# Will this change to a Trainium2 kernel pass its check?

The kernel runs 3 model parts in a row (whispe, codegen350, persimmon) on the 8 cores of one Trainium2 chip. It is written with Tile and Bass and kept as a source tree under src/, which a build step joins into one file. The check builds it, runs it in the instruction-level simulator with the race detector on, and compares the outputs with a reference. The source before the change passes.

## The change

~~~diff
--- a/src/codegen350/qkv.py
+++ b/src/codegen350/qkv.py
@@ -33,8 +33,8 @@
 def rotate(K, b):
     S, m = K.sem, K.mem
     if b == 0:
-        K.pool.wait_ge(S.colv, 2)
-        K.dve.wait_ge(S.colv, 2)
+        K.pool.wait_ge(S.colv, 3)
+        K.dve.wait_ge(S.colv, 3)
     else:
         K.pe.wait_ge(S.r1, 2)
         K.pool.wait_ge(S.aug, AUG0 + 4)
--- a/src/codegen350/tables.py
+++ b/src/codegen350/tables.py
@@ -1,13 +1,12 @@
 from src.codegen350.config import AUG0
 from src.common.kit import BF
-from src.common.stream import landed
-from src.whispe.config import load
+from src.common.vectors import LANDED
 def widen(K):
     S, m = K.sem, K.mem
     K.pool.wait_ge(S.aug, AUG0)
-    for x, (raw, name) in enumerate(((m.rcos, "rcos"), (m.rsin, "rsin"))):
+    K.pool.wait_ge(S.small, LANDED)
+    for x, raw in enumerate((m.rcos, m.rsin)):
         K.pool.memset(m.wide[:, x], 1.0 - x).then_inc(S.t2, 1)
-        K.pool.wait_ge(*landed(K, load(name)))
         K.pool.wait_ge(S.t2, x + 1)
         for h in range(2):
             for e in range(2):
--- a/src/common/arena.py
+++ b/src/common/arena.py
@@ -48,7 +48,7 @@
     ("y", [128, 5, 256], BF), ("y3", [128, 4, 128], BF),
 )
 E1, _ = lay(E["mixg"][2], ("bcol", [128, 16, 32], BF), ("bup3", [128, 8], F32))
-PRELUDE = ("s16", "s32", "veca")
+PRELUDE = ("s16", "s32")
 assert A3["wd3"][2] + 6 * 4096 <= A["wq1"][2]
 assert END_A3 <= END_A and END_B2 <= END_B and END_E <= TOP, (END_A3 - END_A, END_B2 - END_B, END_E - TOP)
 class Arena:
--- a/src/common/consts.py
+++ b/src/common/consts.py
@@ -28,32 +28,13 @@
         rows = rows_of(a)
         unit = m.ident[rows, 32 * a : 32 * a + 4][0:4].unsqueeze(2).broadcast_to([4, 4, 32])
         nc.gpsimd.tensor_copy(out=m.spread[rows][0:4].rearrange("p (j t) -> p j t", j=4), in_=unit)
-def vectors(K):
-    nc, m, ins = K.nc, K.mem, K.ins
-    w = lambda n: ins["whispe_" + n]
-    load = lambda dst, src: nc.scalar.dma_start(out=dst, in_=src)
+def first_vectors(K):
+    nc, m, w = K.nc, K.mem, lambda n: K.ins["whispe_" + n]
     for at, n in ((0, "g_a"), (4, "b_a")):
-        load(m.veca[at : at + 4, :], w(n).rearrange("(j c) -> j c", j=4))
-    load(m.veca[8:9, 0:128], row(w("b_q")))
-    load(m.veca[8:9, 128:256], row(w("b_k")))
-    load(m.bv1[:], row(w("b_v")))
-    for a, n in enumerate(("whispe_g_m", "whispe_b_m", "codegen350_g_a", "codegen350_b_a")):
-        load(m.vecq[rows_of(a)][0:4], ins[n].rearrange("(j c) -> j c", j=4))
-    at = 0
-    for n in ("whispe_b_up", "codegen350_b_up", "persimmon_b_up", "persimmon_g_m", "persimmon_b_m"):
-        src = ins[n].rearrange("(r c) -> r c", c=256)
-        load(m.vecb[at : at + src.shape[0]], src)
-        at += src.shape[0]
-    load(m.bo1[:], row(w("b_o")))
-    load(m.bd12[0:1], row(w("b_down")))
-    load(m.bd12[32:33], row(ins["codegen350_b_down"]))
-def first_columns(K):
-    nc, m = K.nc, K.mem
-    out = K.mem.bank(7).bitcast(BF)
-    for v in range(4):
-        part = m.veca[:, v:256:2] if v < 2 else m.veca[:, 128 * (v - 2) : 128 * (v - 1)]
-        nc.tensor.transpose(out[:, 32 * v : 32 * v + 9], part, m.ident[0:9, 0:9])
-    nc.vector.tensor_copy(out=m.cola[:], in_=out[:, 0:128].rearrange("p (v r) -> p v r", v=4)[:, :, 0:9])
+        nc.scalar.dma_start(out=m.veca[at : at + 4, :], in_=w(n).rearrange("(j c) -> j c", j=4))
+    nc.scalar.dma_start(out=m.veca[8:9, 0:128], in_=row(w("b_q")))
+    nc.scalar.dma_start(out=m.veca[8:9, 128:256], in_=row(w("b_k")))
+    nc.scalar.dma_start(out=m.bv1[:], in_=row(w("b_v")))
 def warm(K, n, bank):
     for _ in range(n):
         K.pe.matmul(K.mem.bank(bank)[:, 0:128], lhsT=K.mem.ident[:], rhs=K.mem.ident[:], start=True, stop=True)
--- a/src/common/sems.py
+++ b/src/common/sems.py
@@ -7,7 +7,7 @@
     dv cmb cmo vr pw hq tq hs
     up ge dn ea ev
     fo yq
-    col colv tab tp4 tq4
+    small col colv tab tp4 tq4
     rq sw t2 r1 rr vt vtt ve
     sq fa fu bc br be bs bu
     f3 y3
--- a/src/common/vectors.py
+++ b/src/common/vectors.py
@@ -1,4 +1,31 @@
-from src.common.kit import BF, rows_of
+from src.common.kit import BF, row, rows_of
+LANDED = 14 * 16
+def small_loads(K):
+    m, ins = K.mem, K.ins
+    quads = ("whispe_g_m", "whispe_b_m", "codegen350_g_a", "codegen350_b_a")
+    loads = [(m.vecq[rows_of(a)][0:4], ins[n].rearrange("(j c) -> j c", j=4)) for a, n in enumerate(quads)]
+    at = 0
+    for n in ("whispe_b_up", "codegen350_b_up", "persimmon_b_up", "persimmon_g_m", "persimmon_b_m"):
+        src = ins[n].rearrange("(r c) -> r c", c=256)
+        loads.append((m.vecb[at : at + src.shape[0]], src))
+        at += src.shape[0]
+    loads += [(m.bo1[:], row(ins["whispe_b_o"])), (m.bd12[0:1], row(ins["whispe_b_down"])), (m.bd12[32:33], row(ins["codegen350_b_down"]))]
+    loads += [(t[:], ins["codegen350_" + n].rearrange("(i p) f -> p i f", p=128)) for t, n in ((m.rcos, "cos"), (m.rsin, "sin"))]
+    for dst, src in loads:
+        K.sp.dma_start(out=dst, in_=src).then_inc(K.sem.small, 16)
+def columns(K, raw, n):
+    out = K.mem.bank(7).bitcast(BF)
+    for v in range(4):
+        part = raw[:, v:256:2] if v < 2 else raw[:, 128 * (v - 2) : 128 * (v - 1)]
+        ins = K.pe.transpose(out[:, 32 * v : 32 * v + n], part, K.mem.ident[0:n, 0:n])
+    ins.then_inc(K.sem.col, 1)
+    return out[:, 0:128].rearrange("p (v r) -> p v r", v=4)[:, :, 0:n]
+def first_columns(K):
+    src = columns(K, K.mem.veca, 9)
+    def keep():
+        K.dve.wait_ge(K.sem.col, 1)
+        K.dve.tensor_copy(out=K.mem.cola[:], in_=src).then_inc(K.sem.colv, 1)
+    return keep
 def quad_tables(K):
     S, m = K.sem, K.mem
     K.pe.wait_ge(S.mx, 12)
@@ -8,12 +35,8 @@
         K.act.wait_ge(S.tp4, a + 2)
         K.act.copy(out=m.tableq[:, a : a + 2, :], in_=m.bank(a, 2).rearrange("p (a c) -> p a c", a=2)[:, :, 0:256]).then_inc(S.tq4, 1)
 def later_vectors(K):
-    S, m = K.sem, K.mem
-    out = m.bank(7).bitcast(BF)
-    for v in range(4):
-        part = m.vecb[:, v:256:2] if v < 2 else m.vecb[:, 128 * (v - 2) : 128 * (v - 1)]
-        ins = K.pe.transpose(out[:, 32 * v : 32 * v + 24], part, m.ident[0:24, 0:24])
-    ins.then_inc(S.col, 1)
-    K.dve.wait_ge(S.col, 1)
-    K.dve.tensor_copy(out=m.colb[:], in_=out[:, 0:128].rearrange("p (v r) -> p v r", v=4)[:, :, 0:24]).then_inc(S.colv, 1)
+    K.pe.wait_ge(K.sem.small, LANDED)
+    src = columns(K, K.mem.vecb, 24)
+    K.dve.wait_ge(K.sem.col, 2)
+    K.dve.tensor_copy(out=K.mem.colb[:], in_=src).then_inc(K.sem.colv, 1)
 
--- a/src/schedule.py
+++ b/src/schedule.py
@@ -1,7 +1,7 @@
 from src.codegen350 import config as second
 from src.codegen350 import loads as second_loads
 from src.codegen350 import order as codegen350
-from src.common import consts, quadnorm, stream
+from src.common import consts, quadnorm, stream, vectors
 from src.common.exchange import SENT
 from src.common.outputs import landed_rows, store
 from src.persimmon import config as third
@@ -12,13 +12,16 @@
 from src.whispe import loads as first_loads
 from src.whispe import order as whispe
 def prelude(K):
-    consts.vectors(K)
+    consts.first_vectors(K)
     consts.units(K)
     consts.masks(K)
-    consts.first_columns(K)
 def weights(K):
     stream.stream(K, 0, first_loads.first_loads(K))
-    stream.stream(K, first.load("wo0"), first_loads.loads(K))
+    whispe_weights = first_loads.loads(K)
+    stream.stream(K, first.load("wo0"), whispe_weights[:2])
+    vectors.small_loads(K)
+    stream.stream(K, first.load("wo2"), whispe_weights[2:])
+    stream.stream(K, first.load("xq0"), first_loads.own_tokens(K))
     stream.stream(K, second.load("wq"), second_loads.loads(K))
     stream.stream(K, third.load("wu0"), third_loads.loads(K))
     K.sp.wait_ge(*quadnorm.arrived(K, 5))
--- a/src/whispe/config.py
+++ b/src/whispe/config.py
@@ -2,7 +2,7 @@
 NAME = "whispe_"
 BLOCKS, TILES, CHUNKS = 3, 6, 8
 HEADS = Attention(keys=768, causal=False, piece0={0: 0, 1: 6, 2: 12}, score_banks=(0, 2), mix_bank=6)
-LOADS = "x0 x1 wq x2 x3 wk wv x4 x5 wo0 wo1 wo2 wo3 xq0 xq1 xq2 xq3 wu0 wu1 wd0 wd1 rcos rsin".split()
+LOADS = "x0 x1 wq x2 x3 wk wv x4 x5 wo0 wo1 wo2 wo3 wu0 wu1 wd0 wd1 xq0 xq1 xq2 xq3".split()
 def load(name):
     return LOADS.index(name)
 
--- a/src/whispe/ffn.py
+++ b/src/whispe/ffn.py
@@ -8,7 +8,7 @@
         if b == 0:
             K.pe.wait_ge(*landed(K, load("wu0")))
             K.pe.wait_ge(*landed(K, load("wu1")))
-            K.act.wait_ge(K.sem.colv, 1)
+            K.act.wait_ge(K.sem.colv, 2)
     ffn.up(K, 4 * b + m, m, K.mem.wu1, CHUNKS, lambda c: quadnorm.gathered(K, b, c))
     if m % 2:
         if (b, m) == (2, 1):
--- a/src/whispe/loads.py
+++ b/src/whispe/loads.py
@@ -8,14 +8,14 @@
     return [x(0), x(1), head(m.wq1, "w_q"), x(2), x(3), head(m.wk1, "w_k"), head(m.wv1, "w_v"), x(4), x(5)]
 def loads(K):
     m, w = K.mem, lambda n: K.ins["whispe_" + n]
-    pid = K.sp.partition_id()
-    mine = w("x").rearrange("(b s t) n -> s t b n", b=3, s=8)[bass.ds(pid, 1)].rearrange("o t b n -> (o t) b n")
     wo, wu, wd = w("w_o").rearrange("(s p) n -> p s n", s=8), by_chunk(w("w_up")), w("w_down").rearrange("(k p) n -> p k n", p=128)
     return [
         *[(m.wo1[:, s : s + 2], wo[:, s : s + 2]) for s in range(0, 8, 2)],
-        *[(m.xq[rows_of(j)], mine[:, :, quarter(j)]) for j in range(4)],
         *[(chunked(m.wu1[:])[:, j : j + 2], wu[:, j : j + 2]) for j in (0, 2)],
         *[(m.wd1[:, k : k + 2], wd[:, k : k + 2]) for k in (0, 2)],
-        *[(t[:], K.ins["codegen350_" + n].rearrange("(i p) f -> p i f", p=128)) for t, n in ((m.rcos, "cos"), (m.rsin, "sin"))],
     ]
+def own_tokens(K):
+    pid = K.sp.partition_id()
+    mine = K.ins["whispe_x"].rearrange("(b s t) n -> s t b n", b=3, s=8)[bass.ds(pid, 1)].rearrange("o t b n -> (o t) b n")
+    return [(K.mem.xq[rows_of(j)], mine[:, :, quarter(j)]) for j in range(4)]
 
--- a/src/whispe/norm_in.py
+++ b/src/whispe/norm_in.py
@@ -34,6 +34,7 @@
 def gain(K, b):
     S, m = K.sem, K.mem
     engines = (K.act,) if b < 2 else (K.act, K.dve)
+    K.act.wait_ge(S.colv, 1)
     for eng in engines:
         eng.wait_ge(S.tr, 2 * b + 2)
     for c in range(8):
--- a/src/whispe/order.py
+++ b/src/whispe/order.py
@@ -6,11 +6,13 @@
 from src.whispe.config import HEADS
 def heads(K):
     K.act.preload_act_table_set("exp_and_others")
+    keep_columns = vectors.first_columns(K)
     consts.warm(K, 44, 6)
     stats(K, 0)
     for i in (0, 1):
         norm_in.normalize(K, i)
         norm_in.turn(K, i)
+    keep_columns()
     consts.warm(K, 12, 6)
     stats(K, 1)
     norm_in.gain(K, 0)
@@ -58,7 +60,7 @@
                 scores.score_half(K, HEADS, r, r, T)
             if (b, k) in ((0, 5), (1, 3)):
                 if b == 0:
-                    K.pe.wait_ge(K.sem.colv, 1)
+                    K.pe.wait_ge(K.sem.colv, 2)
                 scores.maxima_row(K, HEADS, b + 1, b + 1, bank=7)
             if (b, k) == (2, 2):
                 oproj.turn(K, 0)
--- a/src/whispe/qkv.py
+++ b/src/whispe/qkv.py
@@ -23,6 +23,8 @@
 def project_v(K, b):
     S, m = K.sem, K.mem
     K.pe.wait_ge(*landed(K, load("wv")))
+    if b == 1:
+        K.pe.wait_ge(S.colv, 1)
     for T in range(2):
         out, at = bank_v(K, b)[:, 128 * T : 128 * T + 128], 256 * b + 128 * T
         K.pe.matmul(out, lhsT=m.ones[0:1, 0:128], rhs=m.bv1[:], start=True, stop=False)
~~~

## Review

The diff drops veca from PRELUDE in src/common/arena.py, moves first_columns from src/common/consts.py to src/common/vectors.py with semaphore waits, and adds the count small. This look, from those names, asks where PRELUDE, veca, cola, vecq, vecb, bv1, bank 7, col and colv are placed, raised and awaited in src.

~~~text
$ grep -rnE 'PRELUDE|veca|cola\b|vecb|vecq|bv1|S\.colv?\b|sem\.colv?\b|bank\(7|bank=7|first_columns|later_vectors|quad_tables|widen\(' src
src/schedule.py:18:    consts.first_columns(K)
src/common/arena.py:15:    ("bv1", [1, 128], BF), ("bo1", [1, 1024], BF),
src/common/arena.py:37:    ("veca", [9, 256], BF), ("vecb", [24, 256], BF), ("cola", [128, 4, 9], F32), ("colb", [128, 4, 24], F32),
src/common/arena.py:39:    ("vecq", [128, 256], BF), ("spread", [128, 128], BF), ("tableq", [128, 4, 256], BF),
src/common/arena.py:51:PRELUDE = ("s16", "s32", "veca")
src/common/arena.py:63:                if name not in PRELUDE:
src/common/consts.py:36:        load(m.veca[at : at + 4, :], w(n).rearrange("(j c) -> j c", j=4))
src/common/consts.py:37:    load(m.veca[8:9, 0:128], row(w("b_q")))
src/common/consts.py:38:    load(m.veca[8:9, 128:256], row(w("b_k")))
src/common/consts.py:39:    load(m.bv1[:], row(w("b_v")))
src/common/consts.py:41:        load(m.vecq[rows_of(a)][0:4], ins[n].rearrange("(j c) -> j c", j=4))
src/common/consts.py:45:        load(m.vecb[at : at + src.shape[0]], src)
src/common/consts.py:50:def first_columns(K):
src/common/consts.py:52:    out = K.mem.bank(7).bitcast(BF)
src/common/consts.py:54:        part = m.veca[:, v:256:2] if v < 2 else m.veca[:, 128 * (v - 2) : 128 * (v - 1)]
src/common/consts.py:56:    nc.vector.tensor_copy(out=m.cola[:], in_=out[:, 0:128].rearrange("p (v r) -> p v r", v=4)[:, :, 0:9])
src/common/vectors.py:2:def quad_tables(K):
src/common/vectors.py:6:        K.pe.matmul(m.bank(a)[:, 0:256], lhsT=m.spread[rows_of(a)][0:4], rhs=m.vecq[rows_of(a)][0:4], start=True, stop=True).then_inc(S.tp4, 1)
src/common/vectors.py:10:def later_vectors(K):
src/common/vectors.py:12:    out = m.bank(7).bitcast(BF)
src/common/vectors.py:14:        part = m.vecb[:, v:256:2] if v < 2 else m.vecb[:, 128 * (v - 2) : 128 * (v - 1)]
src/common/vectors.py:16:    ins.then_inc(S.col, 1)
src/common/vectors.py:17:    K.dve.wait_ge(S.col, 1)
src/common/vectors.py:18:    K.dve.tensor_copy(out=m.colb[:], in_=out[:, 0:128].rearrange("p (v r) -> p v r", v=4)[:, :, 0:24]).then_inc(S.colv, 1)
src/common/quadnorm.py:5:    return K.mem.bank(7 if q in (0, 2) else 6)
src/whispe/norm_in.py:41:        g, bias = m.cola[:, u, j : j + 1], m.cola[:, u, 4 + j : 5 + j]
src/whispe/order.py:41:    vectors.later_vectors(K)
src/whispe/order.py:61:                    K.pe.wait_ge(K.sem.colv, 1)
src/whispe/order.py:62:                scores.maxima_row(K, HEADS, b + 1, b + 1, bank=7)
src/whispe/order.py:69:            vectors.quad_tables(K)
src/whispe/order.py:103:    tables.widen(K)
src/whispe/ffn.py:11:            K.act.wait_ge(K.sem.colv, 1)
src/whispe/qkv.py:28:        K.pe.matmul(out, lhsT=m.ones[0:1, 0:128], rhs=m.bv1[:], start=True, stop=False)
src/whispe/qkv.py:39:    bias = m.cola[:, 2 + x, 8:9]
src/persimmon/fuse.py:40:    S, m, out = K.sem, K.mem, K.mem.bank(7)[:, 0:8]
src/codegen350/config.py:6:HEADS = Attention(keys=512, causal=True, piece0={3: 18, 4: 22}, score_banks=(2, 3), mix_bank=7)
src/codegen350/tables.py:5:def widen(K):
src/codegen350/tables.py:18:    out = m.bank(7).bitcast(BF)
src/codegen350/tables.py:29:    ins.then_inc(S.colv, 1)
src/codegen350/qkv.py:36:        K.pool.wait_ge(S.colv, 2)
(41 lines in all)
~~~

The list shows the raisers of colv in vectors.py line 18 and codegen350/tables.py line 29, veca and vecb at arena.py line 37, and bank 7 written by several files. Line 63 of arena.py treats PRELUDE names apart. This look asks where veca, rcos, rsin, vecq and xq lie, who shares their bytes, and what exclusion from PRELUDE does.

~~~text
$ cat -n src/common/arena.py | sed -n '1,80p'
1	from math import prod
2	from concourse import mybir
3	from src.common.kit import BF, F32
4	BASE, TOP = 16512, 229344
5	def lay(at, *rows):
6	    plan = {}
7	    for name, shape, dtype in rows:
8	        plan[name] = (shape, dtype, at)
9	        at += (prod(shape[1:]) * (4 if dtype == F32 else 2) + 31) // 32 * 32
10	    return plan, at
11	A, END_A = lay(
12	    BASE,
13	    ("x", [128, 6, 1024], BF), ("h1", [128, 8, 768], BF),
14	    ("wq1", [128, 8, 128], BF), ("wk1", [128, 8, 128], BF), ("wv1", [128, 8, 128], BF),
15	    ("bv1", [1, 128], BF), ("bo1", [1, 1024], BF),
16	)
17	A2, _ = lay(BASE, ("tmp3", [128, 2, 1024], BF), ("wide", [128, 2, 4, 128], BF))
18	A3, END_A3 = lay(BASE, ("wd3", [128, 8, 2048], BF))
19	B, END_B = lay(END_A, ("wo1", [128, 8, 1024], BF), ("wu1", [128, 8, 512], BF), ("wd1", [128, 4, 1024], BF))
20	B2, END_B2 = lay(
21	    END_A,
22	    ("w3", [128, 8, 1024], BF),
23	    ("turn_q", [128, 2, 256], BF), ("turn_1", [128, 2, 256], F32), ("turn_2", [128, 2, 256], F32), ("turn_v", [128, 256], BF),
24	    ("relu3", [128, 4, 256], F32), ("bd3", [1, 2048], BF), ("brow", [128, 1024], BF),
25	)
26	C, END_C = lay(
27	    END_B,
28	    ("wq2", [128, 8, 128], BF), ("wk2", [128, 8, 128], BF), ("wv2", [128, 8, 128], BF),
29	    ("wo2", [128, 1024], BF), ("wu2", [128, 8, 512], BF), ("wd2", [128, 4, 1024], BF),
30	)
31	D, END_D = lay(END_C, ("wu3", [128, 16, 1024], BF))
32	E, END_E = lay(
33	    END_D,
34	    ("ident", [128, 128], BF), ("ones", [128, 128], BF), ("sel", [128, 2, 32], BF),
35	    ("quad", [128, 4, 32], F32), ("mask_qk", [128, 128], BF), ("mask_kq", [128, 128], BF),
36	    ("swap", [128, 128], BF), ("s16", [128, 16], F32), ("s32", [128, 32], F32), ("half", [128, 1], F32),
37	    ("veca", [9, 256], BF), ("vecb", [24, 256], BF), ("cola", [128, 4, 9], F32), ("colb", [128, 4, 24], F32),
38	    ("bd12", [33, 1024], BF),
39	    ("vecq", [128, 256], BF), ("spread", [128, 128], BF), ("tableq", [128, 4, 256], BF),
40	    ("cos", [128, 512], BF), ("sin", [128, 512], BF), ("rcos", [128, 4, 16], BF), ("rsin", [128, 4, 16], BF),
41	    ("stat1", [128, 6, 2, 6], F32), ("mv1", [128, 6, 2], F32), ("rstd1", [128, 6], F32),
42	    ("qn", [128, 768], BF), ("kn", [128, 768], BF), ("qa", [128, 2, 768], BF), ("ka", [128, 2, 768], BF), ("v", [128, 6, 2, 65], BF),
43	    ("mcol", [128, 2, 4], BF), ("mpart", [128, 2, 2], BF), ("pT", [128, 4, 2, 256], BF), ("rsum", [128, 4], F32),
44	    ("mix", [128, 5, 2, 128], BF), ("mixT", [128, 2, 256], BF), ("mixg", [32, 3, 8, 128], BF), ("mixgT", [128, 2, 8, 32], BF), ("xq", [128, 3, 256], BF), ("z", [128, 3, 256], F32),
45	    ("stat", [128, 6, 6], F32), ("mv", [128, 6, 2], F32), ("var", [128, 6], F32), ("rstd", [128, 6], F32),
46	    ("cent", [128, 2, 256], F32), ("hq", [128, 2, 256], BF), ("hT", [128, 6, 256], BF),
47	    ("every", [128, 3, 8, 256], BF), ("hid", [128, 2, 4, 256], BF), ("part", [128, 2, 2, 1024], BF), ("pe", [128, 3, 2, 1024], BF),
48	    ("y", [128, 5, 256], BF), ("y3", [128, 4, 128], BF),
49	)
50	E1, _ = lay(E["mixg"][2], ("bcol", [128, 16, 32], BF), ("bup3", [128, 8], F32))
51	PRELUDE = ("s16", "s32", "veca")
52	assert A3["wd3"][2] + 6 * 4096 <= A["wq1"][2]
53	assert END_A3 <= END_A and END_B2 <= END_B and END_E <= TOP, (END_A3 - END_A, END_B2 - END_B, END_E - TOP)
54	class Arena:
55	    def __init__(self, nc, stack):
56	        stack.enter_context(nc.sbuf_tensor("arena", [128, TOP - BASE], mybir.dt.uint8))
57	        self.psum = stack.enter_context(nc.psum_tensor("banks", [128, 8 * 512], F32))
58	        self.placed = []
59	        for plan in (A, A2, A3, B, B2, C, D, E, E1):
60	            for name, (shape, dtype, at) in plan.items():
61	                t = nc.alloc_sbuf_tensor_at(name, shape, dtype, offset=at)
62	                setattr(self, name, t)
63	                if name not in PRELUDE:
64	                    self.placed.append(t)
65	    def bank(self, i, n=1):
66	        return self.psum[:, 512 * i : 512 * (i + n)]
~~~

arena.py lines 37 to 40 give veca, vecb, vecq, rcos and rsin rows of their own in plan E, and wide lies over x from line 17; lines 63 and 64 append non-PRELUDE tensors to placed. The hunk in schedule.py moves first_columns out of prelude. Where does schedule.py place the prelude and the body, and what does done list?

~~~text
$ cat -n src/schedule.py | sed -n '1,80p'
1	from src.codegen350 import config as second
2	from src.codegen350 import loads as second_loads
3	from src.codegen350 import order as codegen350
4	from src.common import consts, quadnorm, stream
5	from src.common.exchange import SENT
6	from src.common.outputs import landed_rows, store
7	from src.persimmon import config as third
8	from src.persimmon import loads as third_loads
9	from src.persimmon import order as persimmon
10	from src.persimmon.out import landed_on
11	from src.whispe import config as first
12	from src.whispe import loads as first_loads
13	from src.whispe import order as whispe
14	def prelude(K):
15	    consts.vectors(K)
16	    consts.units(K)
17	    consts.masks(K)
18	    consts.first_columns(K)
19	def weights(K):
20	    stream.stream(K, 0, first_loads.first_loads(K))
21	    stream.stream(K, first.load("wo0"), first_loads.loads(K))
22	    stream.stream(K, second.load("wq"), second_loads.loads(K))
23	    stream.stream(K, third.load("wu0"), third_loads.loads(K))
24	    K.sp.wait_ge(*quadnorm.arrived(K, 5))
25	    landed_rows(K, K.sp, (0, 1), K.sem.got0)
26	def finish(K):
27	    S = K.sem
28	    K.pool.wait_ge(S.sent, 24 * SENT)
29	    K.pool.wait_ge(S.sent_p0, 6 * SENT)
30	    K.pool.wait_ge(S.sent_p1, 4 * SENT)
31	    landed_on(K, K.dve, 1)
32	    landed_on(K, K.dve, 2)
33	    landed_on(K, K.act, 3)
34	    K.pool.nop().then_inc(S.fin, 1)
35	    K.act.nop().then_inc(S.fin, 1)
36	def layers(K):
37	    S, m = K.sem, K.mem
38	    prelude(K)
39	    done = {(S.got0, 1): [K.y0[:, :]], (S.got0b, 1): [K.y0b[:, :]], (S.got1, 1): [K.y1[:, :]], **{(S.got2[n], 1): [K.y2[n][:, :]] for n in range(4)}, (S.fin, 2): [*(t[:] for t in m.placed), m.psum[:]]}
40	    with K.tc.tile_critical(name="layers", done=done):
41	        weights(K)
42	        whispe.heads(K)
43	        whispe.rounds(K)
44	        whispe.blocks(K)
45	        codegen350.layer(K)
46	        persimmon.layer(K)
47	        finish(K)
48	    store(K)
~~~

schedule.py line 38 puts the prelude before tile_critical, which lists placed tensors and psum in done at line 39; how its entry waits work is not shown there. The hunk in order.py queues the column transposes ahead of warm and the copy after two normalizes. In what order do whispe heads and rounds run, and where is colv awaited?

~~~text
$ cat -n src/whispe/order.py | sed -n '1,80p'
1	from src.codegen350 import norm as next_norm
2	from src.codegen350 import tables
3	from src.common import consts, exchange, quadnorm, scores, softmax, vectors
4	from src.persimmon import fuse
5	from src.whispe import ffn, first_scores, norm_in, oproj, out, qkv
6	from src.whispe.config import HEADS
7	def heads(K):
8	    K.act.preload_act_table_set("exp_and_others")
9	    consts.warm(K, 44, 6)
10	    stats(K, 0)
11	    for i in (0, 1):
12	        norm_in.normalize(K, i)
13	        norm_in.turn(K, i)
14	    consts.warm(K, 12, 6)
15	    stats(K, 1)
16	    norm_in.gain(K, 0)
17	    for i in (2, 3):
18	        norm_in.normalize(K, i)
19	        norm_in.turn(K, i)
20	    stats(K, 2)
21	    qkv.project(K, 0)
22	    norm_in.gain(K, 1)
23	    keep(K, 0)
24	    for i in (4, 5):
25	        norm_in.normalize(K, i)
26	        norm_in.turn(K, i)
27	    qkv.project(K, 1)
28	    norm_in.gain(K, 2)
29	    keep(K, 1)
30	    qkv.project_qk(K, 2)
31	    first_scores.part(K, 0)
32	    qkv.project_v(K, 2)
33	    keep(K, 2)
34	    exchange.hello(K)
35	    K.pe.wait_ge(K.sem.hevv, 4)
36	    first_scores.part(K, 1)
37	    K.pe.wait_ge(K.sem.qe, 9)
38	    consts.warm(K, 12, 0)
39	    scores.maxima_row(K, HEADS, 0, 0)
40	    scores.score_half(K, HEADS, 1, 1, 0)
41	    vectors.later_vectors(K)
42	    K.pe.wait_ge(K.sem.aug, 12)
43	def stats(K, b):
44	    for i in (2 * b, 2 * b + 1):
45	        norm_in.stats(K, i)
46	def keep(K, b):
47	    for x in range(3):
48	        qkv.keep(K, b, x)
49	def rounds(K):
50	    ahead = {(0, 1): (1, 1), (0, 4): (2, 0), (1, 1): (2, 1)}
51	    for b in range(3):
52	        for k in range(6):
53	            softmax.piece(K, HEADS, b, b, k)
54	            if k >= 2:
55	                softmax.values(K, HEADS, b, b, k - 2)
56	            if (b, k) in ahead:
57	                r, T = ahead[b, k]
58	                scores.score_half(K, HEADS, r, r, T)
59	            if (b, k) in ((0, 5), (1, 3)):
60	                if b == 0:
61	                    K.pe.wait_ge(K.sem.colv, 1)
62	                scores.maxima_row(K, HEADS, b + 1, b + 1, bank=7)
63	            if (b, k) == (2, 2):
64	                oproj.turn(K, 0)
65	            if (b, k) == (2, 3):
66	                oproj.project(K, 0)
67	        softmax.values(K, HEADS, b, b, 4)
68	        if b == 2:
69	            vectors.quad_tables(K)
70	            quadnorm.combine(K, 0)
71	            oproj.finish(K, 0)
72	        softmax.values(K, HEADS, b, b, 5)
73	        if b == 0:
74	            exchange.wait_hello(K)
75	        oproj.deal_mix(K, b)
76	def blocks(K):
77	    quadnorm.turn(K, 0, 0)
78	    oproj.turn(K, 1)
79	    oproj.project(K, 1)
80	    K.pe.wait_ge(K.sem.tq4, 2)
~~~

LOADS in the diff loses rcos and rsin and moves xq after wd1. This look, from landed, load and the stream calls in the diff, asks which readers name xq, wu and wd in src.

~~~text
$ grep -rnE 'landed\(|def load|LOADS|def stream|stream\(|BEFORE|FIRST_LOAD|\bload\(|load_sem|S\.load|sem\.load|partition_id|sp\.dma_start|AUG0 ?=' src
src/schedule.py:20:    stream.stream(K, 0, first_loads.first_loads(K))
src/schedule.py:21:    stream.stream(K, first.load("wo0"), first_loads.loads(K))
src/schedule.py:22:    stream.stream(K, second.load("wq"), second_loads.loads(K))
src/schedule.py:23:    stream.stream(K, third.load("wu0"), third_loads.loads(K))
src/common/outputs.py:7:    pid = K.nc.partition_id()
src/common/outputs.py:12:            K.sp.dma_start(out=out, in_=src[:, :])
src/common/stream.py:2:def stream(K, first, loads, depth=RING):
src/common/stream.py:11:        K.sp.dma_start(out=dst, in_=src).then_inc(ring[k % RING], 16)
src/common/stream.py:12:def landed(K, k):
src/common/consts.py:36:        load(m.veca[at : at + 4, :], w(n).rearrange("(j c) -> j c", j=4))
src/common/consts.py:37:    load(m.veca[8:9, 0:128], row(w("b_q")))
src/common/consts.py:38:    load(m.veca[8:9, 128:256], row(w("b_k")))
src/common/consts.py:39:    load(m.bv1[:], row(w("b_v")))
src/common/consts.py:41:        load(m.vecq[rows_of(a)][0:4], ins[n].rearrange("(j c) -> j c", j=4))
src/common/consts.py:45:        load(m.vecb[at : at + src.shape[0]], src)
src/common/consts.py:47:    load(m.bo1[:], row(w("b_o")))
src/common/consts.py:48:    load(m.bd12[0:1], row(w("b_down")))
src/common/consts.py:49:    load(m.bd12[32:33], row(ins["codegen350_b_down"]))
src/whispe/config.py:5:LOADS = "x0 x1 wq x2 x3 wk wv x4 x5 wo0 wo1 wo2 wo3 xq0 xq1 xq2 xq3 wu0 wu1 wd0 wd1 rcos rsin".split()
src/whispe/config.py:6:def load(name):
src/whispe/config.py:7:    return LOADS.index(name)
src/whispe/norm_in.py:7:    K.dve.wait_ge(*landed(K, load(f"x{i}")))
src/whispe/ffn.py:9:            K.pe.wait_ge(*landed(K, load("wu0")))
src/whispe/ffn.py:10:            K.pe.wait_ge(*landed(K, load("wu1")))
src/whispe/ffn.py:24:        K.pe.wait_ge(*landed(K, load("wd0")))
src/whispe/ffn.py:32:            K.pe.wait_ge(*landed(K, load("wd1")))
src/whispe/loads.py:9:def loads(K):
src/whispe/loads.py:11:    pid = K.sp.partition_id()
src/whispe/qkv.py:17:        K.pe.wait_ge(*landed(K, load(name)))
src/whispe/qkv.py:25:    K.pe.wait_ge(*landed(K, load("wv")))
src/whispe/oproj.py:31:            K.dve.wait_ge(*landed(K, load(f"xq{j}")))
src/whispe/oproj.py:37:            K.pe.wait_ge(*landed(K, load(f"wo{s // 2}")))
src/persimmon/fuse.py:8:    K.act.wait_ge(*landed(K, load(f"wu{8 + c}")))
src/persimmon/fuse.py:13:    K.dve.wait_ge(*landed(K, load(f"wu{c}")))
src/persimmon/config.py:1:from src.codegen350.config import LOADS as SECOND
src/persimmon/config.py:2:from src.whispe.config import LOADS as FIRST
src/persimmon/config.py:7:LOADS = [*(f"wu{c + 8 * f}" for c in range(8) for f in range(2)), *(f"wd{k}{n}" for k in range(8) for n in range(2)), "bd"]
src/persimmon/config.py:8:def load(name):
src/persimmon/config.py:9:    return len(FIRST) + len(SECOND) + LOADS.index(name)
src/persimmon/ffn.py:33:                K.pe.wait_ge(*landed(K, load(f"wd{k}{half}")))
(58 lines in all)
~~~

config.py line 5, order.py lines 7 to 42 and the grep showed the index order and that later_vectors follows part, maxima_row and score_half; colv is awaited in order.py line 61 and ffn.py line 11. The grep for landed showed norm_in.py line 7. In norm_in.py, which banks does turn use, which engines read cola, and what do they wait for?

~~~text
$ cat -n src/whispe/norm_in.py | sed -n '1,60p'
1	from src.common.kit import ACT, ALU, BF, EPS, block
2	from src.common.stream import landed
3	from src.whispe.config import load
4	def stats(K, i):
5	    S, m = K.sem, K.mem
6	    st, mv, rstd = m.stat1[:, i], m.mv1[:, i, :], m.rstd1[:, i : i + 1]
7	    K.dve.wait_ge(*landed(K, load(f"x{i}")))
8	    for g in range(2):
9	        ins = K.dve.bn_stats(out=st[:, g, :], in_=m.x[:, i, 512 * g : 512 * g + 512])
10	    ins.then_inc(S.dv, 1)
11	    K.dve.wait_ge(S.dv, 2 * i + 1)
12	    K.dve.bn_aggr(out=mv, in_=st.rearrange("p g s -> p (g s)")).then_inc(S.dv, 1)
13	    K.dve.wait_ge(S.dv, 2 * i + 2)
14	    K.dve.tensor_scalar(out=rstd, in0=mv[:, 1:2], scalar1=EPS, scalar2=None, op0=ALU.add).then_inc(S.st, 1)
15	    K.pool.wait_ge(S.st, i + 1)
16	    K.pool.tensor_tensor(out=rstd, in0=rstd, in1=m.half[:], op=ALU.pow).then_inc(S.pw1, 1)
17	def normalize(K, i):
18	    S, m = K.sem, K.mem
19	    K.dve.wait_ge(S.pw1, i + 1)
20	    x = m.x[:, i, :]
21	    K.dve.tensor_scalar(out=x, in0=x, scalar1=m.mv1[:, i, 0:1], scalar2=m.rstd1[:, i : i + 1], op0=ALU.subtract, op1=ALU.mult).then_inc(S.nrm, 1)
22	def turned(K, b):
23	    return K.mem.bank(2 * (b % 2), 2).bitcast(BF).rearrange("p (c t) -> p c t", c=8)
24	def turn(K, i):
25	    S, m, b = K.sem, K.mem, i // 2
26	    K.pe.wait_ge(S.nrm, i + 1)
27	    if b == 2 and i % 2 == 0:
28	        K.pe.wait_ge(S.hev, 8)
29	    for c in range(8):
30	        j, u = divmod(c, 2)
31	        at = 128 * (i % 2)
32	        ins = K.pe.transpose(turned(K, b)[:, c, at : at + 128], m.x[:, i, 256 * j + u : 256 * (j + 1) : 2], m.ident[:])
33	    ins.then_inc(S.tr, 1)
34	def gain(K, b):
35	    S, m = K.sem, K.mem
36	    engines = (K.act,) if b < 2 else (K.act, K.dve)
37	    for eng in engines:
38	        eng.wait_ge(S.tr, 2 * b + 2)
39	    for c in range(8):
40	        j, u = divmod(c, 2)
41	        g, bias = m.cola[:, u, j : j + 1], m.cola[:, u, 4 + j : 5 + j]
42	        out, src = m.h1[:, c, block(b)], turned(K, b)[:, c, :]
43	        if b == 2 and c >= 4:
44	            K.dve.tensor_scalar(out=out, in0=src, scalar1=g, scalar2=bias, op0=ALU.mult, op1=ALU.add).then_inc(S.hevv, 1)
45	        else:
46	            K.act.activation(out=out, in_=src, func=ACT.Identity, scale=g, bias=bias).then_inc(S.hev, 1)
47	def wait_chunk(K, b, c):
48	    if b < 2:
49	        K.pe.wait_ge(K.sem.hev, 8 * b + c + 1)
50	    elif c >= 4:
51	        K.pe.wait_ge(K.sem.hevv, c - 3)
52	    else:
53	        K.pe.wait_ge(K.sem.hev, 16 + c + 1)
~~~

norm_in.py lines 22 to 23 put turn on banks 0 to 3, line 28 makes turn of tile 4 await eight hev by ACT gain, which now waits colv, and line 44 has DVE read cola after that chain. The qkv.py hunk adds colv before project_v block 1. Which banks do project_qk and project_v take, and does any write to bank 7 in qkv.py precede that wait?

~~~text
$ cat -n src/whispe/qkv.py | sed -n '1,60p'
1	from src.common.kit import ACT, block, halves_first, heads
2	from src.common.stream import landed
3	from src.whispe.config import load
4	from src.whispe.norm_in import wait_chunk
5	def bank_qk(K, b):
6	    return K.mem.bank(4 + b % 2)
7	def bank_v(K, b):
8	    return K.mem.bank(6 + b % 2)[:, 0:256]
9	def project(K, b):
10	    project_qk(K, b)
11	    project_v(K, b)
12	def project_qk(K, b):
13	    S, m, o = K.sem, K.mem, bank_qk(K, b)
14	    if b == 2:
15	        K.pe.wait_ge(S.qe, 3)
16	    for x, (w, name) in enumerate(((m.wq1, "wq"), (m.wk1, "wk"))):
17	        K.pe.wait_ge(*landed(K, load(name)))
18	        for c in range(8):
19	            if x == 0:
20	                wait_chunk(K, b, c)
21	            ins = K.pe.matmul(o[:, 256 * x : 256 * x + 256], lhsT=w[:, c, :], rhs=m.h1[:, c, block(b)], start=c == 0, stop=c == 7)
22	        ins.then_inc(S.q, 1)
23	def project_v(K, b):
24	    S, m = K.sem, K.mem
25	    K.pe.wait_ge(*landed(K, load("wv")))
26	    for T in range(2):
27	        out, at = bank_v(K, b)[:, 128 * T : 128 * T + 128], 256 * b + 128 * T
28	        K.pe.matmul(out, lhsT=m.ones[0:1, 0:128], rhs=m.bv1[:], start=True, stop=False)
29	        for c in range(8):
30	            ins = K.pe.matmul(out, lhsT=m.h1[:, c, at : at + 128], rhs=m.wv1[:, c, :], start=False, stop=c == 7)
31	    ins.then_inc(S.q, 1)
32	def keep(K, b, x):
33	    S, m = K.sem, K.mem
34	    K.act.wait_ge(S.q, 3 * b + max(x + 1, 2))
35	    if x == 2:
36	        K.act.copy(out=m.v[:, 2 * b : 2 * b + 2, :, 0:64], in_=bank_v(K, b).rearrange("p (T h c) -> p T h c", T=2, h=2)).then_inc(S.qe, 1)
37	        return
38	    dst, apart = ((m.qn, m.qa), (m.kn, m.ka))[x]
39	    bias = m.cola[:, 2 + x, 8:9]
40	    out = dst[:, block(b)]
41	    src = bank_qk(K, b)[:, 256 * x : 256 * x + 256]
42	    if x == 0:
43	        out, src = halves_first(out), src.rearrange("q (s T p) -> q s T p", s=8, T=2)
44	    K.act.activation(out=out, in_=src, func=ACT.Identity, bias=bias).then_inc(S.qe, 1)
45	    if b == 0:
46	        K.pool.wait_ge(S.pw1, 6)
47	    K.pool.wait_ge(S.qe, 3 * b + x + 1)
48	    for h in range(2):
49	        K.pool.tensor_copy(out=apart[0:64, h, block(b)], in_=dst[heads(h), block(b)]).then_inc(S.aug, 1)
~~~

qkv.py line 8 puts project_v block 1 on bank 7 while blocks 0 and 2 use bank 6 and line 6 puts queries on banks 4 and 5, so the new wait stands before the only bank 7 write seen there. How does stream.py pick rings, wait and limit depth, and what does landed count?

~~~text
$ grep -rnE '.*' src/common/stream.py
1:from src.common.sems import RING
2:def stream(K, first, loads, depth=RING):
3:    ring = K.sem.ring
4:    for k, (dst, src, *gates) in enumerate(loads, first):
5:        for gate in gates:
6:            K.sp.wait_ge(*gate)
7:        if k >= RING:
8:            K.sp.wait_ge(ring[k % RING], 16 * (k // RING))
9:        if k >= depth and depth < RING:
10:            K.sp.wait_ge(ring[(k - depth) % RING], 16 * ((k - depth) // RING + 1))
11:        K.sp.dma_start(out=dst, in_=src).then_inc(ring[k % RING], 16)
12:def landed(K, k):
13:    return K.sem.ring[k % RING], 16 * (k // RING + 1)
14:def by_chunk(ap):
15:    return ap.rearrange("(j p u) n -> p j u n", j=4, u=2)
16:def chunked(t):
17:    return t.rearrange("p (j u) n -> p j u n", u=2)
~~~

In stream.py SP waits for a load's gates (lines 5 to 6), for an earlier landing on the same ring slot (line 8) and, with a depth below RING, for one on another slot (line 10). The moved small loads are not issued through stream, and the diff makes PE and Pool wait for small. arena.py line 17 puts wide over x, and the hunk in tables.py replaces two rcos and rsin waits. What does tables.py do around lines 5 to 29, and which engine raises colv there?

~~~text
$ cat -n src/codegen350/tables.py | sed -n '1,40p'
1	from src.codegen350.config import AUG0
2	from src.common.kit import BF
3	from src.common.stream import landed
4	from src.whispe.config import load
5	def widen(K):
6	    S, m = K.sem, K.mem
7	    K.pool.wait_ge(S.aug, AUG0)
8	    for x, (raw, name) in enumerate(((m.rcos, "rcos"), (m.rsin, "rsin"))):
9	        K.pool.memset(m.wide[:, x], 1.0 - x).then_inc(S.t2, 1)
10	        K.pool.wait_ge(*landed(K, load(name)))
11	        K.pool.wait_ge(S.t2, x + 1)
12	        for h in range(2):
13	            for e in range(2):
14	                ins = K.pool.tensor_copy(out=m.wide[:, x, :, 64 * h + e : 64 * h + 32 : 2], in_=raw[:])
15	    ins.then_inc(S.t2, 1)
16	def turn(K):
17	    S, m = K.sem, K.mem
18	    out = m.bank(7).bitcast(BF)
19	    K.pe.wait_ge(S.t2, 3)
20	    K.pe.wait_ge(S.hs, 3)
21	    for x in range(2):
22	        for i in range(4):
23	            at = 512 * x + 128 * i
24	            ins = K.pe.transpose(out[:, at : at + 128], m.wide[:, x, i, :], m.ident[:])
25	    ins.then_inc(S.tab, 1)
26	    K.dve.wait_ge(S.tab, 1)
27	    for x, table in enumerate((m.cos, m.sin)):
28	        ins = K.dve.tensor_copy(out=table[:], in_=out[:, 512 * x : 512 * x + 512])
29	    ins.then_inc(S.colv, 1)
~~~

tables.py lines 16 to 29 use bank 7 after t2 and hs, and line 29 raises colv on DVE, making the new third count. This look asks which engines read vecq, bo1 and bd12, and what RING is.

~~~text
$ grep -rnE 'm\.(bo1|bd12|rcos|rsin|colb|spread|cola|xq|wide)\b|mem\.(bo1|bd12|rcos|rsin|colb|wide|xq|bank\(7)|RING =|AUG0 =|tables\.|bias_row|memset|first_scores|bank\(b|bd12' src
src/common/arena.py:38:    ("bd12", [33, 1024], BF),
src/common/consts.py:4:    nc.gpsimd.memset(m.ident[:], 1.0)
src/common/consts.py:6:    nc.vector.memset(m.ones[:], 1.0)
src/common/consts.py:7:    nc.vector.memset(m.half[:], -0.5)
src/common/consts.py:8:    nc.vector.memset(m.sel[:], 0.0)
src/common/consts.py:18:        nc.gpsimd.memset(mask[:], 0.0)
src/common/consts.py:24:        eng.memset(t[64:128].rearrange("p h t -> p (h t)").bitcast(F32), 0.0)
src/common/consts.py:25:    nc.gpsimd.memset(m.ka[64:65, :, :], 1.0)
src/common/consts.py:26:    nc.gpsimd.memset(m.v[:, :, :, 64:65], 1.0)
src/common/consts.py:30:        nc.gpsimd.tensor_copy(out=m.spread[rows][0:4].rearrange("p (j t) -> p j t", j=4), in_=unit)
src/common/consts.py:47:    load(m.bo1[:], row(w("b_o")))
src/common/consts.py:48:    load(m.bd12[0:1], row(w("b_down")))
src/common/consts.py:49:    load(m.bd12[32:33], row(ins["codegen350_b_down"]))
src/common/consts.py:52:    out = K.mem.bank(7).bitcast(BF)
src/common/consts.py:56:    nc.vector.tensor_copy(out=m.cola[:], in_=out[:, 0:128].rearrange("p (v r) -> p v r", v=4)[:, :, 0:9])
src/common/consts.py:59:        K.pe.matmul(K.mem.bank(bank)[:, 0:128], lhsT=K.mem.ident[:], rhs=K.mem.ident[:], start=True, stop=True)
src/common/vectors.py:6:        K.pe.matmul(m.bank(a)[:, 0:256], lhsT=m.spread[rows_of(a)][0:4], rhs=m.vecq[rows_of(a)][0:4], start=True, stop=True).then_inc(S.tp4, 1)
src/common/vectors.py:18:    K.dve.tensor_copy(out=m.colb[:], in_=out[:, 0:128].rearrange("p (v r) -> p v r", v=4)[:, :, 0:24]).then_inc(S.colv, 1)
src/common/fold.py:9:        K.pe.matmul(out[rows_of(j)], lhsT=m.ones[at : at + 1, 0:32], rhs=m.bd12[at : at + 1, quarter(j)], start=True, stop=False)
src/common/quadnorm.py:5:    return K.mem.bank(7 if q in (0, 2) else 6)
src/common/scores.py:6:    out = [m.bank(banks[h], 2 if A.keys > 512 else 1) for h in range(2)]
src/common/sems.py:1:RING = 8
src/whispe/norm_in.py:41:        g, bias = m.cola[:, u, j : j + 1], m.cola[:, u, 4 + j : 5 + j]
src/whispe/order.py:5:from src.whispe import ffn, first_scores, norm_in, oproj, out, qkv
src/whispe/order.py:31:    first_scores.part(K, 0)
src/whispe/order.py:36:    first_scores.part(K, 1)
src/whispe/order.py:103:    tables.widen(K)
src/whispe/order.py:115:            tables.turn(K)
src/whispe/ffn.py:17:            ffn.gelu(K, 4 * b + t, K.mem.colb[:, 2 + t % 2, t // 2 : t // 2 + 1], K.mem.hid[:, b % 2, t, :])
src/whispe/loads.py:16:        *[(m.xq[rows_of(j)], mine[:, :, quarter(j)]) for j in range(4)],
src/whispe/loads.py:19:        *[(t[:], K.ins["codegen350_" + n].rearrange("(i p) f -> p i f", p=128)) for t, n in ((m.rcos, "cos"), (m.rsin, "sin"))],
src/whispe/qkv.py:39:    bias = m.cola[:, 2 + x, 8:9]
src/whispe/oproj.py:34:        K.pe.matmul(out[rows_of(j)], lhsT=m.ones[0:1, 0:32], rhs=m.bo1[0:1, quarter(j)], start=True, stop=False)
src/whispe/oproj.py:42:    K.dve.tensor_tensor(out=m.z[:, b, :], in0=out, in1=m.xq[:, b, :], op=ALU.add).then_inc(S.zc, 1)
src/persimmon/fuse.py:12:    K.act.activation(out=tmp, in_=m.wu3[:, 8 + c, :], func=ACT.Copy, scale=m.colb[:, u, GAIN + 4 + j : GAIN + 5 + j]).then_inc(S.fa, 1)
src/persimmon/fuse.py:17:    g0 = m.colb[:, u, GAIN + j : GAIN + j + 1]
src/persimmon/fuse.py:21:    src = m.colb[:, 0:2, BIAS : BIAS + 8].rearrange("p u r -> p r u").unsqueeze(3).broadcast_to([128, 8, 2, 32])
src/persimmon/fuse.py:23:def bias_rows(K):
src/persimmon/fuse.py:40:    S, m, out = K.sem, K.mem, K.mem.bank(7)[:, 0:8]
src/persimmon/fuse.py:46:    up = m.colb[:, 2:4, UP : UP + 4].rearrange("p v r -> p r v")
(47 lines in all)
~~~

The list gives readers of bo1, bd12 and vecq on PE, colb in ffn and fuse, xq on DVE, and RING 8. In the LOADS and sems hunks, LOADS has two names fewer, and one semaphore is added. How do the second and third kernels derive their first index, and how are semaphores in sems.py allocated?

~~~text
$ grep -rnE 'len\(|FIRST|semaphore|Sem|AUG0|split\(\)|clear|tile_critical|TileContext|import .*LOADS' src
src/main.py:4:from src.common.sems import Sems
src/main.py:19:        K = Kit(tc, ins, outs, Arena(nc, stack), Sems(tc))
src/schedule.py:40:    with K.tc.tile_critical(name="layers", done=done):
src/common/ffn.py:23:            start=start and k == 0, stop=stop and k == len(terms) - 1,
src/common/sems.py:15:""".split()
src/common/sems.py:25:""".split()
src/common/sems.py:26:class Sems:
src/common/sems.py:28:        self.ring = [tc.alloc_semaphore(f"ring{i}") for i in range(RING)]
src/common/sems.py:30:            setattr(self, name, tc.alloc_semaphore(name))
src/common/sems.py:32:            setattr(self, name, tc.alloc_semaphore(name, fresh=True))
src/whispe/config.py:5:LOADS = "x0 x1 wq x2 x3 wk wv x4 x5 wo0 wo1 wo2 wo3 xq0 xq1 xq2 xq3 wu0 wu1 wd0 wd1 rcos rsin".split()
src/persimmon/config.py:1:from src.codegen350.config import LOADS as SECOND
src/persimmon/config.py:2:from src.whispe.config import LOADS as FIRST
src/persimmon/config.py:9:    return len(FIRST) + len(SECOND) + LOADS.index(name)
src/build.py:148:            end = old if isinstance(old, int) else col + len(old.encode())
src/build.py:195:        where.append((len(out), name.replace(".", "/") + ".py"))
src/build.py:197:    target = Path(sys.argv[1]) if len(sys.argv) > 1 else SRC.parent / f"tile_{NAME}.py"
src/build.py:202:    print(f"{target.name}: {len(order)} modules, {len(out)} lines")
src/codegen350/config.py:2:from src.whispe.config import LOADS as BEFORE
src/codegen350/config.py:7:LOADS = "wq wk wv wo wu0 wu1 wu2 wu3 wd0 wd1 wd2 wd3".split()
src/codegen350/config.py:9:AUG0 = 12
src/codegen350/config.py:11:    return len(BEFORE) + LOADS.index(name)
src/codegen350/tables.py:1:from src.codegen350.config import AUG0
src/codegen350/tables.py:7:    K.pool.wait_ge(S.aug, AUG0)
src/codegen350/qkv.py:1:from src.codegen350.config import AUG0, CHUNKS, Q0, load
src/codegen350/qkv.py:40:        K.pool.wait_ge(S.aug, AUG0 + 4)
src/codegen350/qkv.py:69:    K.pe.wait_ge(K.sem.aug, AUG0 + 8)
~~~

codegen350/config.py line 11 and persimmon/config.py line 9 derive indices from the first list's length, so two fewer names shift the indices of these two parts alike. With the change veca is in placed and read inside the critical section, and one more semaphore is allocated. What do the docs say of limits on semaphores?

~~~text
$ grep -rnE 'tile_critical|alloc_semaphore|done=|[Ss]emaphores? (are|is|left|limit|in all|per)|[0-9]+ semaphores' docs
(library or docs, not printed)
~~~

The docs pages gave this: a NeuronCore has 256 hardware semaphores. How done bears on the waits at a section's entry was not read in full. The count of allocated semaphores was not shown and stays open. Does the changed kernel pass its check?

## Verdict

1. The change moves the veca transposes and the cola copy into the section, sends fourteen small loads through SP under small, and moves xq behind wd1.
2. Before, the transposes and twelve of the fourteen small loads stood in the prelude, and rcos and rsin were streamed inside the section. Now veca joins placed, listed in done (arena.py 63, schedule.py 39), like bv1. The entry wait for it is likely, not read in full.
3. Bank 7: turn uses banks 0 to 3 (norm_in.py 23), project_v block 1 uses bank 7 (whispe/qkv.py 8) and now awaits colv 1 first. Before later_vectors PE awaits qe 9 (order.py 37).
4. cola: ACT awaits colv 1 in gain. DVE gain of block 2 follows tr, whose turn awaits hev 8 (norm_in.py 28), after ACT.
5. colv: DVE raises it three times in order: keep_columns, later_vectors, tables.py 29. Waits rise from 1 to 2 and 2 to 3.
6. small: 4 + 5 + 3 + 2 = 14 loads, 16 each, and both waits ask for the full 14 * 16. PE waits before vecq, vecb, bo1 and bd12, Pool before rcos and rsin.
7. Rings: streamed order equals LOADS, and later indices use its length (codegen350/config.py 11, persimmon/config.py 9). SP waits in stream for landings and for the gates that a load carries (stream.py 5 to 10).
8. Deadlock weighs most: PE raises col before turn, and DVE waits after normalize 1. No cycle there. The semaphore total is open, likely within the limit.

Forecast: passes.

## The check

~~~text
tile_stack_whispe_codegen350_persimmon.py: 40 modules, 1451 lines
Relative error of output 0 in the simulator: 3.332e-03
Relative error of output 1 in the simulator: 4.742e-03
Relative error of output 2 in the simulator: 5.692e-03
1 passed
~~~

## What the pass rests on

The check bore out the answer passes, with relative errors of 3.332e-03, 4.742e-03 and 5.692e-03. The safety seems to rest most on the ACT wait for colv in gain of norm_in.py, from which the later DVE read of cola also follows. Does the check report a race on cola once that wait is gone?

The wait for colv 1 at the head of gain in src/whispe/norm_in.py makes ACT read cola after keep_columns has copied it on DVE. Without it ACT gain of block 0 awaits only tr 2. PE raises that after nrm 2, which DVE raises in normalize of tile 1, and keep_columns stands behind that on DVE. So nothing orders the copy before the first activation that takes scale and bias from cola, and the race detector should report the DVE write and the ACT read of cola.

~~~diff
--- a/src/whispe/norm_in.py
+++ b/src/whispe/norm_in.py
@@ -34,7 +34,6 @@
 def gain(K, b):
     S, m = K.sem, K.mem
     engines = (K.act,) if b < 2 else (K.act, K.dve)
-    K.act.wait_ge(S.colv, 1)
     for eng in engines:
         eng.wait_ge(S.tr, 2 * b + 2)
     for c in range(8):
~~~

Data race: the race detector likely stops the run with a RaceCondition on cola between the DVE copy of keep_columns and the ACT activation of gain for block 0.

~~~text
tile_stack_whispe_codegen350_persimmon.py: 40 modules, 1450 lines
E   concourse.bass_interp.WorkerRaceCondition: Worker process crashed during simulation: 1 (exit code 1), 2 (exit code 1), 3 (exit code 1), 4 (exit code 1), 5 (exit code 1), 6 (exit code 1), 7 (exit code 1), 8 (exit code 1)
E   Worker 1 raised bass_rust.RaceCondition: Single-core race (core 0)
E   READ(timed_kernel/cola_134) without proper synchronization with prior op WRITE(timed_kernel/cola_134) which is DVE instruction #25, but this READ is only synchronized with DVE instructions through #24.
E   Prior Instruction I-469 : DVE TensorCopy wait:S[col]>=1 out=[dt.float32@timed_kernel/cola_134_set:[[36, 128], [1, 36]]] in=[dt.bfloat16@banks_set+7168:[[8192, 128], [32, 4], [1, 9]]]  update:S[colv]++1 layer=timed_kernel
E   Current Instruction I-501 : ACT Activation wait:S[tr]>=2 out=[dt.bfloat16@timed_kernel/h1_95_set:[[6144, 128], [1, 256]]] in=[dt.bfloat16@banks_set:[[8192, 128], [1, 256]], dt.float32@timed_kernel/cola_134_set+4:[[36, 128], [1, 1]], dt.float32@timed_kernel/cola_134_set:[[36, 128], [1, 1]], 0] func=ActivationFunctionType.Identity  update:S[hev]++1 layer=timed_kernel
E   Prior WRITE AP: PhysicalAccessPattern(ap=[[36, 128], [1, 36]], offset=0, dtype=dt.float32, dynamic_ap_info=None, memref='timed_kernel/cola_134', memsetref='timed_kernel/cola_134_set', shape_register=None, bass_ap=None)
E   Current READ AP: PhysicalAccessPattern(ap=[[36, 128], [1, 1]], offset=4, dtype=dt.float32, dynamic_ap_info=None, memref='timed_kernel/cola_134', memsetref='timed_kernel/cola_134_set', shape_register=None, bass_ap=None)
E   Shadow view of prior WRITE:103
E   Shadow view of current READ:127
E   Prior Instruction Traceback:
E     File "test_sim_stack_whispe_codegen350_persimmon.py", line 1161, in test_tile_stack_whispe_codegen350_persimmon
E       _rtest()
E     File "test_sim_stack_whispe_codegen350_persimmon.py", line 867, in test_tile_stack_whispe_codegen350_persimmon
E       _ret = tile_stack_whispe_codegen350_persimmon_kernel(tc, ins, outs)
E     File "src/main.py:24, in tile_stack_whispe_codegen350_persimmon_kernel
E       schedule__layers(K)
E     File "src/schedule.py:45, in schedule__layers
E       whispe_order__heads(K)
E     File "src/whispe/order.py:15, in whispe_order__heads
E       keep_columns()
E     File "src/common/vectors.py:27, in keep
E       K.dve.tensor_copy(out=K.mem.cola[:], in_=src).then_inc(K.sem.colv, 1)
E   Current Instruction Traceback:
E     File "test_sim_stack_whispe_codegen350_persimmon.py", line 1161, in test_tile_stack_whispe_codegen350_persimmon
E       _rtest()
E     File "test_sim_stack_whispe_codegen350_persimmon.py", line 867, in test_tile_stack_whispe_codegen350_persimmon
E       _ret = tile_stack_whispe_codegen350_persimmon_kernel(tc, ins, outs)
E     File "src/main.py:24, in tile_stack_whispe_codegen350_persimmon_kernel
E       schedule__layers(K)
E     File "src/schedule.py:45, in schedule__layers
E       whispe_order__heads(K)
E     File "src/whispe/order.py:18, in whispe_order__heads
E       whispe_norm_in__gain(K, 0)
E     File "src/whispe/norm_in.py:46, in whispe_norm_in__gain
E       K.act.activation(out=out, in_=src, func=common_kit__ACT.Identity, scale=g, bias=bias).then_inc(S.hev, 1)
E   caused by RuntimeError: in instruction I-501: OpDebugInfo(OpDebugInfoData { op_name: None, tensorizer_id: None, filename: Some("tile_stack_whispe_codegen350_persimmon.py"), lineno: Some(957), bass_funcname: Some("whispe_norm_in__gain"), kernel_name: Some("test_tile_stack_whispe_codegen350_persimmon:timed_kernel"), 
E   (The other workers' errors are in this exception's `raised`, and on stderr.)
1 failed
~~~

## Why

The change moves the cola copy from the prelude into the section: in src/common/vectors.py PE raises col after the veca transposes into bank 7, and DVE awaits col, copies into cola and raises colv. In src/whispe/norm_in.py, gain makes ACT await colv 1 before it reads cola. The changed kernel passed. With that one wait removed, all eight workers crashed, and worker 1's RaceCondition names the DVE copy and the ACT read of cola, synchronized with DVE through #24 while the copy is #25. The runs do not isolate veca in placed, the small count, the colv wait in project_v or the reordered loads. Here ACT's first read of cola held with the copy in the prelude, or in the section with colv awaited, and failed with the copy in the section and gain awaiting only tr.

Read before the verdict: src/common/arena.py:1-80, src/schedule.py:1-80, src/whispe/order.py:1-80, src/whispe/norm_in.py:1-60, src/whispe/qkv.py:1-60, src/codegen350/tables.py:1-40.
